# Will this change to a Trainium2 kernel pass its check?

The kernel runs 3 model parts in a row (whispe, codegen350, persimmon) on the 8 cores of one Trainium2 chip. It is written with Tile and Bass and kept as a source tree under src/, which a build step joins into one file. The check builds it, runs it in the instruction-level simulator with the race detector on, and compares the outputs with a reference. The source before the change passes.

## The change

~~~diff
--- a/src/codegen350/qkv.py
+++ b/src/codegen350/qkv.py
@@ -3,7 +3,7 @@
 from src.common.kit import ALU, BF, block, heads
 from src.common.stream import landed
 T0 = 3
-def project(K, b):
+def project(K, b, which=range(3)):
     S, m = K.sem, K.mem
     K.pe.wait_ge(*quadnorm.arrived(K, 3 + b))
     if b == 0:
@@ -13,8 +13,9 @@
         K.pe.wait_ge(S.rq, 2)
         K.pe.wait_ge(S.ve, 1)
     outs = (m.bank(2)[:, 0:256], m.bank(2)[:, 256:512], m.bank(3)[:, 0:256])
-    for out, w, name in zip(outs, (m.wq2, m.wk2, m.wv2), ("wq", "wk", "wv")):
-        K.pe.wait_ge(*landed(K, load(name)))
+    for x in which:
+        out, w = outs[x], (m.wq2, m.wk2, m.wv2)[x]
+        K.pe.wait_ge(*landed(K, load(("wq", "wk", "wv")[x])))
         for c in range(CHUNKS):
             ins = K.pe.matmul(out, lhsT=w[:, c, :], rhs=quadnorm.gathered(K, b, c), start=c == 0, stop=c == CHUNKS - 1)
         ins.then_inc(S.q, 1)
@@ -66,7 +67,6 @@
     K.act.copy(out=m.v[:, 2 * b : 2 * b + 2, :, 0:64], in_=out.rearrange("p (T h c) -> p T h c", T=2, h=2)).then_inc(S.ve, 1)
 def wait_heads(K):
     S = K.sem
-    K.pe.wait_ge(S.rr, 4)
     K.pe.wait_ge(S.aug, AUG0 + 8)
     K.pe.wait_ge(S.ve, 2)
 
--- a/src/common/arena.py
+++ b/src/common/arena.py
@@ -36,11 +36,11 @@
     ("swap", [128, 128], BF), ("s16", [128, 16], F32), ("s32", [128, 32], F32), ("half", [128, 1], F32),
     ("veca", [9, 256], BF), ("vecb", [24, 256], BF), ("cola", [128, 4, 9], F32), ("colb", [128, 4, 24], F32),
     ("bd12", [33, 1024], BF),
-    ("vecq", [128, 256], BF), ("spread", [128, 128], BF), ("tableq", [128, 4, 256], BF),
+    ("tableq", [128, 4, 256], BF),
     ("cos", [128, 512], BF), ("sin", [128, 512], BF), ("rcos", [128, 4, 16], BF), ("rsin", [128, 4, 16], BF),
     ("stat1", [128, 6, 2, 6], F32), ("mv1", [128, 6, 2], F32), ("rstd1", [128, 6], F32),
     ("qn", [128, 768], BF), ("kn", [128, 768], BF), ("qa", [128, 2, 768], BF), ("ka", [128, 2, 768], BF), ("v", [128, 6, 2, 65], BF),
-    ("mcol", [128, 2, 4], BF), ("pT", [128, 4, 2, 256], BF), ("rsum", [128, 4], F32),
+    ("mcol", [128, 2, 4], BF), ("mpart", [128, 2, 2], BF), ("pT", [128, 4, 2, 256], BF), ("rsum", [128, 4], F32),
     ("mix", [128, 5, 2, 128], BF), ("mixT", [128, 2, 256], BF), ("mixg", [32, 3, 8, 128], BF), ("mixgT", [128, 2, 8, 32], BF), ("xq", [128, 3, 256], BF), ("z", [128, 3, 256], F32),
     ("stat", [128, 6, 6], F32), ("mv", [128, 6, 2], F32), ("var", [128, 6], F32), ("rstd", [128, 6], F32),
     ("cent", [128, 2, 256], F32), ("hq", [128, 2, 256], BF), ("hT", [128, 6, 256], BF),
--- a/src/common/attention.py
+++ b/src/common/attention.py
@@ -28,7 +28,7 @@
     if A.causal:
         for h in range(2):
             K.pe.matmul(out[h][:, q0:top], lhsT=m.ident[:], rhs=m.mask_qk[:], start=False, stop=True).then_inc(S.sc, 1)
-    K.dve.wait_ge(S.sc, 4 * r + 2 * T + 2)
+    K.dve.wait_ge(S.sc, 4 * r + 2 * T - 2)
     width = 1024 if A.keys > 512 else 512
     step = (banks[1] - banks[0]) * 512 // width
     first = banks[0] * 512 // width
--- a/src/common/consts.py
+++ b/src/common/consts.py
@@ -1,4 +1,4 @@
-from src.common.kit import ALU, AX, BF, F32, row, rows_of
+from src.common.kit import ALU, AX, BF, F32, row
 def units(K):
     nc, m = K.nc, K.mem
     nc.gpsimd.memset(m.ident[:], 1.0)
@@ -24,10 +24,6 @@
         eng.memset(t[64:128].rearrange("p h t -> p (h t)").bitcast(F32), 0.0)
     nc.gpsimd.memset(m.ka[64:65, :, :], 1.0)
     nc.gpsimd.memset(m.v[:, :, :, 64:65], 1.0)
-    for a in range(4):
-        rows = rows_of(a)
-        unit = m.ident[rows, 32 * a : 32 * a + 4][0:4].unsqueeze(2).broadcast_to([4, 4, 32])
-        nc.gpsimd.tensor_copy(out=m.spread[rows][0:4].rearrange("p (j t) -> p j t", j=4), in_=unit)
 def vectors(K):
     nc, m, ins = K.nc, K.mem, K.ins
     w = lambda n: ins["whispe_" + n]
@@ -37,8 +33,6 @@
     load(m.veca[8:9, 0:128], row(w("b_q")))
     load(m.veca[8:9, 128:256], row(w("b_k")))
     load(m.bv1[:], row(w("b_v")))
-    for a, n in enumerate(("whispe_g_m", "whispe_b_m", "codegen350_g_a", "codegen350_b_a")):
-        load(m.vecq[rows_of(a)][0:4], ins[n].rearrange("(j c) -> j c", j=4))
     at = 0
     for n in ("whispe_b_up", "codegen350_b_up", "persimmon_b_up", "persimmon_g_m", "persimmon_b_m"):
         src = ins[n].rearrange("(r c) -> r c", c=256)
--- a/src/common/sems.py
+++ b/src/common/sems.py
@@ -2,12 +2,12 @@
 LOCAL = """
     st pw1 nrm tr hev hevv
     q qe aug
-    sc mx mr mq s2 ex av rs mix
+    sc sc0 mx mp mr mq s2 ex av rs mix
     mt mg zp zc
     dv cmb cmo vr pw hq tq hs
     up ge dn ea ev
     fo yq
-    col colv tab tp4 tq4
+    col colv tab
     rq sw t2 r1 rr vt vtt ve
     sq fa fu bc br be bs bu
     f3 y3
--- a/src/common/vectors.py
+++ b/src/common/vectors.py
@@ -1,11 +1,10 @@
-from src.common.kit import BF, rows_of
+from src.common.kit import BF
+from src.common.stream import landed
+from src.whispe.config import load
 def quad_tables(K):
-    S, m = K.sem, K.mem
     for a in range(4):
-        K.pe.matmul(m.bank(a)[:, 0:256], lhsT=m.spread[rows_of(a)][0:4], rhs=m.vecq[rows_of(a)][0:4], start=True, stop=True).then_inc(S.tp4, 1)
-    for a in (0, 2):
-        K.act.wait_ge(S.tp4, a + 2)
-        K.act.copy(out=m.tableq[:, a : a + 2, :], in_=m.bank(a, 2).rearrange("p (a c) -> p a c", a=2)[:, :, 0:256]).then_inc(S.tq4, 1)
+        for j in range(4):
+            K.dve.wait_ge(*landed(K, load(f"q{a}{j}")))
 def later_vectors(K):
     S, m = K.sem, K.mem
     out = m.bank(7).bitcast(BF)
--- a/src/schedule.py
+++ b/src/schedule.py
@@ -47,24 +47,20 @@
     qkv.project(K, 1)
     norm_in.gain(K, 2)
     keep(K, 1)
-    qkv.project(K, 2)
+    qkv.project_qk(K, 2)
+    qkv.first_scores(K, 0)
+    qkv.project_v(K, 2)
     keep(K, 2)
     exchange.hello(K)
     tables.widen(K)
-    K.pe.wait_ge(K.sem.hev, 20)
     K.pe.wait_ge(K.sem.hevv, 4)
-    K.pe.wait_ge(K.sem.qe, 8)
-    attention.score_half(K, A, 0, 0, 0)
+    qkv.first_scores(K, 1)
     K.pe.wait_ge(K.sem.qe, 9)
-    consts.warm(K, 8, 4)
-    attention.score_half(K, A, 0, 0, 1, banks=(4, 6), after=0)
-    K.pe.wait_ge(K.sem.mx, 2)
-    consts.warm(K, 8, 0)
-    vectors.quad_tables(K)
+    consts.warm(K, 12, 0)
     attention.maxima_row(K, A, 0, 0)
-    K.pe.wait_ge(K.sem.tq4, 2)
     attention.score_half(K, A, 1, 1, 0)
     vectors.later_vectors(K)
+    vectors.quad_tables(K)
     K.pe.wait_ge(K.sem.aug, 12)
 def stats(K, b):
     for i in (2 * b, 2 * b + 1):
@@ -106,7 +102,7 @@
     oproj.project(K, 1)
     quadnorm.combine(K, 1)
     oproj.finish(K, 1)
-    consts.warm(K, 24, 0)
+    consts.warm(K, 34, 0)
     for m in range(4):
         ffn1.up(K, 0, m)
         if m == 1:
@@ -154,8 +150,9 @@
         ffn1.deal(K, b, n)
 def codegen(K):
     A = second.HEADS
+    qkv2.project(K, 0, range(2))
     quadnorm.turn(K, 4, 1)
-    qkv2.project(K, 0)
+    qkv2.project(K, 0, range(2, 3))
     qkv2.take(K, 0)
     qkv2.rotate(K, 0)
     qkv2.turn_values(K, 0)
@@ -173,7 +170,7 @@
     out1.send(K, 1)
     ffn2.up(K, 1, 0)
     ffn2.gelu(K, 1, 0)
-    qkv2.wait_heads(K)
+    K.pe.wait_ge(K.sem.rr, 4)
     attention.score_half(K, A, 3, 1, 0)
     ffn2.up(K, 1, 1)
     ffn2.gelu(K, 1, 1)
@@ -182,6 +179,7 @@
     ffn2.up(K, 0, 1, tiles=(0,))
     attention.maxima_row(K, A, 3, 1)
     ffn2.up(K, 0, 1, tiles=(1,))
+    qkv2.wait_heads(K)
     attention.piece(K, A, 3, 1, 0)
     attention.piece(K, A, 3, 1, 1)
     K.pe.wait_ge(K.sem.ge, 18)
@@ -250,10 +248,12 @@
             ffn3.down_first(K, n, T)
             if n and T:
                 out3.add(K, n - 1)
-                out3.send(K, n - 1)
+                if n < 3:
+                    out3.send(K, n - 1)
             if n >= 2 and T:
                 out3.landed_on(K, K.dve, n - 2)
             ffn3.down(K, n, T)
+    out3.send(K, 2)
     out3.add(K, 3)
     out3.send(K, 3)
 def landed_rows(K, eng, folds, got):
--- a/src/whispe/config.py
+++ b/src/whispe/config.py
@@ -2,7 +2,10 @@
 NAME = "whispe_"
 BLOCKS, TILES, CHUNKS = 3, 6, 8
 HEADS = Attention(keys=768, causal=False, piece0={0: 0, 1: 6, 2: 12}, score_banks=(0, 2), mix_bank=6)
-LOADS = "x0 x1 wq x2 x3 wk wv x4 x5 wo0 wo1 wo2 wo3 xq0 xq1 xq2 xq3 wu0 wu1 wd0 wd1".split()
+LOADS = [
+    *"x0 x1 wq x2 x3 wk wv x4 x5 wo0 wo1 wo2 wo3".split(), *(f"q{a}{j}" for a in range(4) for j in range(4)),
+    *"xq0 xq1 xq2 xq3 wu0 wu1 wd0 wd1".split(),
+]
 def load(name):
     return LOADS.index(name)
 
--- a/src/whispe/loads.py
+++ b/src/whispe/loads.py
@@ -1,5 +1,5 @@
 import concourse.bass as bass
-from src.common.kit import quarter, rows_of
+from src.common.kit import quarter, row, rows_of
 from src.common.stream import by_chunk, chunked
 def first_loads(K):
     m, w = K.mem, lambda n: K.ins["whispe_" + n]
@@ -10,9 +10,11 @@
     m, w = K.mem, lambda n: K.ins["whispe_" + n]
     pid = K.sp.partition_id()
     mine = w("x").rearrange("(b s t) n -> s t b n", b=3, s=8)[bass.ds(pid, 1)].rearrange("o t b n -> (o t) b n")
+    tables = [K.ins[n] for n in ("whispe_g_m", "whispe_b_m", "codegen350_g_a", "codegen350_b_a")]
     wo, wu, wd = w("w_o").rearrange("(s p) n -> p s n", s=8), by_chunk(w("w_up")), w("w_down").rearrange("(k p) n -> p k n", p=128)
     return [
         *[(m.wo1[:, s : s + 2], wo[:, s : s + 2]) for s in range(0, 8, 2)],
+        *[(m.tableq[rows_of(j), a], row(v, 256 * j, 256).broadcast_to([32, 256])) for a, v in enumerate(tables) for j in range(4)],
         *[(m.xq[rows_of(j)], mine[:, :, quarter(j)]) for j in range(4)],
         *[(chunked(m.wu1[:])[:, j : j + 2], wu[:, j : j + 2]) for j in (0, 2)],
         *[(m.wd1[:, k : k + 2], wd[:, k : k + 2]) for k in (0, 2)],
--- a/src/whispe/oproj.py
+++ b/src/whispe/oproj.py
@@ -44,7 +44,5 @@
     quadnorm.read(K, b, m.z[:, b, :])
 def finish(K, b):
     m = K.mem
-    if b == 0:
-        K.dve.wait_ge(K.sem.tq4, 2)
     quadnorm.finish(K, b, m.z[:, b, :], m.tableq[:, 0, :], m.tableq[:, 1, :])
 
--- a/src/whispe/qkv.py
+++ b/src/whispe/qkv.py
@@ -1,4 +1,4 @@
-from src.common.kit import ACT, block, halves_first, heads
+from src.common.kit import ACT, ALU, AX, block, halves_first, heads
 from src.common.stream import landed
 from src.whispe.config import load
 from src.whispe.norm_in import wait_chunk
@@ -7,6 +7,9 @@
 def bank_v(K, b):
     return K.mem.bank(6 + b % 2)[:, 0:256]
 def project(K, b):
+    project_qk(K, b)
+    project_v(K, b)
+def project_qk(K, b):
     S, m, o = K.sem, K.mem, bank_qk(K, b)
     if b == 2:
         K.pe.wait_ge(S.qe, 3)
@@ -17,6 +20,8 @@
                 wait_chunk(K, b, c)
             ins = K.pe.matmul(o[:, 256 * x : 256 * x + 256], lhsT=w[:, c, :], rhs=m.h1[:, c, block(b)], start=c == 0, stop=c == 7)
         ins.then_inc(S.q, 1)
+def project_v(K, b):
+    S, m = K.sem, K.mem
     K.pe.wait_ge(*landed(K, load("wv")))
     for T in range(2):
         out, at = bank_v(K, b)[:, 128 * T : 128 * T + 128], 256 * b + 128 * T
@@ -42,4 +47,29 @@
     K.pool.wait_ge(S.qe, 3 * b + x + 1)
     for h in range(2):
         K.pool.tensor_copy(out=apart[0:64, h, block(b)], in_=dst[heads(h), block(b)]).then_inc(S.aug, 1)
+FIRST_BANKS = ((2, 3), (5, 7))
+def first_scores(K, part):
+    S, m = K.sem, K.mem
+    k0, k1 = ((0, 512), (512, 768))[part]
+    K.pe.wait_ge(S.qe, (6, 8)[part])
+    if part == 0:
+        K.pe.wait_ge(S.hev, 16)
+    for T in range(2):
+        if part:
+            K.pe.wait_ge(S.mp, T + 1)
+        for h in range(2):
+            ins = K.pe.matmul(
+                m.bank(FIRST_BANKS[T][h])[:, 0 : k1 - k0], lhsT=m.qn[heads(h), 128 * T : 128 * T + 128], rhs=m.kn[heads(h), k0:k1], start=True, stop=True
+            )
+        ins.then_inc(S.sc0, 1)
+    for T in range(2):
+        K.dve.wait_ge(S.sc0, 2 * part + T + 1)
+        a, b = FIRST_BANKS[T]
+        both = m.psum[:].rearrange("q (x k) -> q x k", k=512)[:, a : b + 1 : b - a, 0 : k1 - k0]
+        out = m.mcol[:, 0, T::2] if part else m.mpart[:, T]
+        K.dve.tensor_reduce(out=out, in_=both, axis=AX.X, op=ALU.max, negate=True).then_inc(S.mp, 1)
+    if part:
+        K.dve.wait_ge(S.mp, 4)
+        cols = m.mcol[:, 0, :].rearrange("q (h T) -> q T h", h=2)
+        K.dve.tensor_tensor(out=cols, in0=cols, in1=m.mpart[:], op=ALU.min).then_inc(S.mx, 4)
 
~~~

## Review

The change rewrites the first attention scores, the quad tables, several waits and the arena. The order of all engine programs is likely set in src/schedule.py. What stands in its first 80 lines, around the changed first scores?

~~~text
$ cat -n src/schedule.py | sed -n '1,80p'
1	from src.codegen350 import config as second
2	from src.codegen350 import ffn as ffn2
3	from src.codegen350 import loads as loads2
4	from src.codegen350 import norm as norm2
5	from src.codegen350 import out as out2
6	from src.codegen350 import qkv as qkv2
7	from src.codegen350 import tables
8	from src.common import attention, consts, exchange, quadnorm, stream, vectors
9	from src.common.exchange import SENT, SHARED
10	from src.persimmon import config as third
11	from src.persimmon import ffn as ffn3
12	from src.persimmon import fuse
13	from src.persimmon import loads as loads3
14	from src.persimmon import norm as norm3
15	from src.persimmon import out as out3
16	from src.whispe import config as first
17	from src.whispe import ffn as ffn1
18	from src.whispe import loads as loads1
19	from src.whispe import norm_in, oproj, qkv
20	from src.whispe import out as out1
21	def prelude(K):
22	    consts.vectors(K)
23	    consts.units(K)
24	    consts.masks(K)
25	    consts.first_columns(K)
26	def whispe_heads(K):
27	    A = first.HEADS
28	    K.act.preload_act_table_set("exp_and_others")
29	    consts.warm(K, 44, 6)
30	    stats(K, 0)
31	    for i in (0, 1):
32	        norm_in.normalize(K, i)
33	        norm_in.turn(K, i)
34	    consts.warm(K, 12, 6)
35	    stats(K, 1)
36	    norm_in.gain(K, 0)
37	    for i in (2, 3):
38	        norm_in.normalize(K, i)
39	        norm_in.turn(K, i)
40	    stats(K, 2)
41	    qkv.project(K, 0)
42	    norm_in.gain(K, 1)
43	    keep(K, 0)
44	    for i in (4, 5):
45	        norm_in.normalize(K, i)
46	        norm_in.turn(K, i)
47	    qkv.project(K, 1)
48	    norm_in.gain(K, 2)
49	    keep(K, 1)
50	    qkv.project(K, 2)
51	    keep(K, 2)
52	    exchange.hello(K)
53	    tables.widen(K)
54	    K.pe.wait_ge(K.sem.hev, 20)
55	    K.pe.wait_ge(K.sem.hevv, 4)
56	    K.pe.wait_ge(K.sem.qe, 8)
57	    attention.score_half(K, A, 0, 0, 0)
58	    K.pe.wait_ge(K.sem.qe, 9)
59	    consts.warm(K, 8, 4)
60	    attention.score_half(K, A, 0, 0, 1, banks=(4, 6), after=0)
61	    K.pe.wait_ge(K.sem.mx, 2)
62	    consts.warm(K, 8, 0)
63	    vectors.quad_tables(K)
64	    attention.maxima_row(K, A, 0, 0)
65	    K.pe.wait_ge(K.sem.tq4, 2)
66	    attention.score_half(K, A, 1, 1, 0)
67	    vectors.later_vectors(K)
68	    K.pe.wait_ge(K.sem.aug, 12)
69	def stats(K, b):
70	    for i in (2 * b, 2 * b + 1):
71	        norm_in.stats(K, i)
72	def keep(K, b):
73	    for x in range(3):
74	        qkv.keep(K, b, x)
75	def whispe_rounds(K):
76	    A = first.HEADS
77	    ahead = {(0, 1): (1, 1), (0, 4): (2, 0), (1, 1): (2, 1)}
78	    for b in range(3):
79	        for k in range(6):
80	            attention.piece(K, A, b, b, k)
~~~

The change alters a wait on the semaphore sc inside src/common/attention.py. Which engines raise and await sc, mx, mr and mq, and in what counts?

~~~text
$ cat -n src/common/attention.py | sed -n '1,80p'
1	from dataclasses import dataclass
2	from src.common.kit import ACT, ALU, AX, BF, block, heads
3	SCALE = 0.125
4	@dataclass(frozen=True)
5	class Attention:
6	    keys: int
7	    causal: bool
8	    piece0: dict
9	    score_banks: tuple
10	    mix_bank: int
11	    def chunks(self, b):
12	        return min(2 * b + 2, self.keys // 128) if self.causal else self.keys // 128
13	    def first(self, b, k):
14	        return max(0, 128 * k - 256 * b) if self.causal else 0
15	def score_half(K, A, r, b, T, banks=None, after=None):
16	    S, m, banks = K.sem, K.mem, banks or A.score_banks
17	    q0 = 256 * b + 128 * T
18	    top = q0 + 128 if A.causal else A.keys
19	    out = [m.bank(banks[h], 2 if A.keys > 512 else 1) for h in range(2)]
20	    K.pe.wait_ge(S.mx, 4 * r + 2 * T if after is None else after)
21	    spans = [(k, min(top, k + 512)) for k in range(0, top, 512)]
22	    for k0, k1 in spans:
23	        for h in range(2):
24	            last = not A.causal and k1 == top
25	            ins = K.pe.matmul(out[h][:, k0:k1], lhsT=m.qn[heads(h), q0 : q0 + 128], rhs=m.kn[heads(h), k0:k1], start=True, stop=not A.causal or k1 < top)
26	            if last:
27	                ins.then_inc(S.sc, 1)
28	    if A.causal:
29	        for h in range(2):
30	            K.pe.matmul(out[h][:, q0:top], lhsT=m.ident[:], rhs=m.mask_qk[:], start=False, stop=True).then_inc(S.sc, 1)
31	    K.dve.wait_ge(S.sc, 4 * r + 2 * T + 2)
32	    width = 1024 if A.keys > 512 else 512
33	    step = (banks[1] - banks[0]) * 512 // width
34	    first = banks[0] * 512 // width
35	    both = m.psum[:].rearrange("q (x k) -> q x k", k=width)[:, first : first + step + 1 : step, 0:top]
36	    K.dve.tensor_reduce(out=m.mcol[:, r % 2, T::2], in_=both, axis=AX.X, op=ALU.max, negate=True).then_inc(S.mx, 2)
37	def maxima_row(K, A, r, b, bank=None):
38	    S, m, n = K.sem, K.mem, A.piece0[r]
39	    out = m.bank(4 + n % 2 if bank is None else bank).bitcast(BF)[64:65, 0:512]
40	    K.pe.wait_ge(S.mx, 4 * r + 4)
41	    if n >= 2 and bank is None:
42	        K.pe.wait_ge(S.ex, n - 1)
43	    for i in range(4):
44	        ins = K.pe.transpose(out[:, 128 * i : 128 * i + 128], m.mcol[:, r % 2, i : i + 1], m.ident[:])
45	    ins.then_inc(S.mr, 1)
46	    K.act.wait_ge(S.mr, r + 1)
47	    K.act.copy(out=m.qa[64:65, :, block(b)], in_=out.rearrange("o (h q) -> o h q", h=2)).then_inc(S.mq, 1)
48	def piece(K, A, r, b, k):
49	    S, m, n, f = K.sem, K.mem, A.piece0[r] + k, A.first(b, k)
50	    bank = m.bank(4 + n % 2)
51	    if k == 0:
52	        K.pe.wait_ge(S.mq, r + 1)
53	    if n >= 2:
54	        K.pe.wait_ge(S.ex, n - 1)
55	    diagonal = A.causal and 128 * k >= 256 * b
56	    K.pe.matmul(bank[:, 0:256], lhsT=m.ident[:], rhs=m.qn[:, 0:256], start=True, stop=True)
57	    for h in range(2):
58	        at = 256 * h + f
59	        ins = K.pe.matmul(bank[:, at : 256 * h + 256], lhsT=m.ka[:, h, 128 * k : 128 * k + 128], rhs=m.qa[:, h, 256 * b + f : 256 * b + 256], start=True, stop=not diagonal)
60	        if diagonal:
61	            ins = K.pe.matmul(bank[:, at : at + 128], lhsT=m.ident[:], rhs=m.mask_kq[:], start=False, stop=True)
62	    ins.then_inc(S.s2, 1)
63	    K.act.wait_ge(S.s2, n + 1)
64	    if n >= 4:
65	        K.act.wait_ge(S.av, n - 3)
66	    both = bank.rearrange("k (h q) -> k h q", h=2)
67	    K.act.activation(out=m.pT[:, n % 4, :, f:256], in_=both[:, :, f:256], func=ACT.Exp, scale=SCALE).then_inc(S.ex, 1)
68	def values(K, A, r, b, k):
69	    S, m, n = K.sem, K.mem, A.piece0[r] + k
70	    bank = m.bank(A.mix_bank)
71	    K.pe.wait_ge(S.ex, n + 1)
72	    if k == 0 and r:
73	        K.pe.wait_ge(S.mix, r)
74	        if r == 4:
75	            K.pe.wait_ge(S.mg, 4)
76	    for T in range(2):
77	        if A.causal and 128 * k >= 256 * b + 128 * (T + 1):
78	            continue
79	        for h in range(2):
80	            ins = K.pe.matmul(
~~~

src/schedule.py lines 50 to 68 and src/common/attention.py lines 20 to 36 show the old order: waits for hev 20, hevv 4 and qe 8 stand before the first scores, and sc rises by 2 per half. Which banks and counts does src/whispe/qkv.py use before the change, and who evacuates them?

~~~text
$ cat -n src/whispe/qkv.py | sed -n '1,44p'
1	from src.common.kit import ACT, block, halves_first, heads
2	from src.common.stream import landed
3	from src.whispe.config import load
4	from src.whispe.norm_in import wait_chunk
5	def bank_qk(K, b):
6	    return K.mem.bank(4 + b % 2)
7	def bank_v(K, b):
8	    return K.mem.bank(6 + b % 2)[:, 0:256]
9	def project(K, b):
10	    S, m, o = K.sem, K.mem, bank_qk(K, b)
11	    if b == 2:
12	        K.pe.wait_ge(S.qe, 3)
13	    for x, (w, name) in enumerate(((m.wq1, "wq"), (m.wk1, "wk"))):
14	        K.pe.wait_ge(*landed(K, load(name)))
15	        for c in range(8):
16	            if x == 0:
17	                wait_chunk(K, b, c)
18	            ins = K.pe.matmul(o[:, 256 * x : 256 * x + 256], lhsT=w[:, c, :], rhs=m.h1[:, c, block(b)], start=c == 0, stop=c == 7)
19	        ins.then_inc(S.q, 1)
20	    K.pe.wait_ge(*landed(K, load("wv")))
21	    for T in range(2):
22	        out, at = bank_v(K, b)[:, 128 * T : 128 * T + 128], 256 * b + 128 * T
23	        K.pe.matmul(out, lhsT=m.ones[0:1, 0:128], rhs=m.bv1[:], start=True, stop=False)
24	        for c in range(8):
25	            ins = K.pe.matmul(out, lhsT=m.h1[:, c, at : at + 128], rhs=m.wv1[:, c, :], start=False, stop=c == 7)
26	    ins.then_inc(S.q, 1)
27	def keep(K, b, x):
28	    S, m = K.sem, K.mem
29	    K.act.wait_ge(S.q, 3 * b + max(x + 1, 2))
30	    if x == 2:
31	        K.act.copy(out=m.v[:, 2 * b : 2 * b + 2, :, 0:64], in_=bank_v(K, b).rearrange("p (T h c) -> p T h c", T=2, h=2)).then_inc(S.qe, 1)
32	        return
33	    dst, apart = ((m.qn, m.qa), (m.kn, m.ka))[x]
34	    bias = m.cola[:, 2 + x, 8:9]
35	    out = dst[:, block(b)]
36	    src = bank_qk(K, b)[:, 256 * x : 256 * x + 256]
37	    if x == 0:
38	        out, src = halves_first(out), src.rearrange("q (s T p) -> q s T p", s=8, T=2)
39	    K.act.activation(out=out, in_=src, func=ACT.Identity, bias=bias).then_inc(S.qe, 1)
40	    if b == 0:
41	        K.pool.wait_ge(S.pw1, 6)
42	    K.pool.wait_ge(S.qe, 3 * b + x + 1)
43	    for h in range(2):
44	        K.pool.tensor_copy(out=apart[0:64, h, block(b)], in_=dst[heads(h), block(b)]).then_inc(S.aug, 1)
~~~

src/common/attention.py lines 37 to 47 show maxima_row waiting for mx and writing row 64 of qa. The new scores use banks 2, 3, 5 and 7. Which banks does src/whispe/norm_in.py use, and which counts of hev and hevv close them?

~~~text
$ cat -n src/whispe/norm_in.py | sed -n '1,53p'
1	from src.common.kit import ACT, ALU, BF, EPS, block
2	from src.common.stream import landed
3	from src.whispe.config import load
4	def stats(K, i):
5	    S, m = K.sem, K.mem
6	    st, mv, rstd = m.stat1[:, i], m.mv1[:, i, :], m.rstd1[:, i : i + 1]
7	    K.dve.wait_ge(*landed(K, load(f"x{i}")))
8	    for g in range(2):
9	        ins = K.dve.bn_stats(out=st[:, g, :], in_=m.x[:, i, 512 * g : 512 * g + 512])
10	    ins.then_inc(S.dv, 1)
11	    K.dve.wait_ge(S.dv, 2 * i + 1)
12	    K.dve.bn_aggr(out=mv, in_=st.rearrange("p g s -> p (g s)")).then_inc(S.dv, 1)
13	    K.dve.wait_ge(S.dv, 2 * i + 2)
14	    K.dve.tensor_scalar(out=rstd, in0=mv[:, 1:2], scalar1=EPS, scalar2=None, op0=ALU.add).then_inc(S.st, 1)
15	    K.pool.wait_ge(S.st, i + 1)
16	    K.pool.tensor_tensor(out=rstd, in0=rstd, in1=m.half[:], op=ALU.pow).then_inc(S.pw1, 1)
17	def normalize(K, i):
18	    S, m = K.sem, K.mem
19	    K.dve.wait_ge(S.pw1, i + 1)
20	    x = m.x[:, i, :]
21	    K.dve.tensor_scalar(out=x, in0=x, scalar1=m.mv1[:, i, 0:1], scalar2=m.rstd1[:, i : i + 1], op0=ALU.subtract, op1=ALU.mult).then_inc(S.nrm, 1)
22	def turned(K, b):
23	    return K.mem.bank(2 * (b % 2), 2).bitcast(BF).rearrange("p (c t) -> p c t", c=8)
24	def turn(K, i):
25	    S, m, b = K.sem, K.mem, i // 2
26	    K.pe.wait_ge(S.nrm, i + 1)
27	    if b == 2 and i % 2 == 0:
28	        K.pe.wait_ge(S.hev, 8)
29	    for c in range(8):
30	        j, u = divmod(c, 2)
31	        at = 128 * (i % 2)
32	        ins = K.pe.transpose(turned(K, b)[:, c, at : at + 128], m.x[:, i, 256 * j + u : 256 * (j + 1) : 2], m.ident[:])
33	    ins.then_inc(S.tr, 1)
34	def gain(K, b):
35	    S, m = K.sem, K.mem
36	    engines = (K.act,) if b < 2 else (K.act, K.dve)
37	    for eng in engines:
38	        eng.wait_ge(S.tr, 2 * b + 2)
39	    for c in range(8):
40	        j, u = divmod(c, 2)
41	        g, bias = m.cola[:, u, j : j + 1], m.cola[:, u, 4 + j : 5 + j]
42	        out, src = m.h1[:, c, block(b)], turned(K, b)[:, c, :]
43	        if b == 2 and c >= 4:
44	            K.dve.tensor_scalar(out=out, in0=src, scalar1=g, scalar2=bias, op0=ALU.mult, op1=ALU.add).then_inc(S.hevv, 1)
45	        else:
46	            K.act.activation(out=out, in_=src, func=ACT.Identity, scale=g, bias=bias).then_inc(S.hev, 1)
47	def wait_chunk(K, b, c):
48	    if b < 2:
49	        K.pe.wait_ge(K.sem.hev, 8 * b + c + 1)
50	    elif c >= 4:
51	        K.pe.wait_ge(K.sem.hevv, c - 3)
52	    else:
53	        K.pe.wait_ge(K.sem.hev, 16 + c + 1)
~~~

The lines show banks 2, 3, 5 and 7 freed by hev 16 and qe 6. The quad tables now come by sixteen loads in the middle of the list in src/whispe/config.py. How does src/common/stream.py derive a semaphore and a count from a load index, and can sixteen more loads change other counts?

~~~text
$ cat -n src/common/stream.py | sed -n '1,17p'
1	from src.common.sems import RING
2	def stream(K, first, loads, depth=RING):
3	    ring = K.sem.ring
4	    for k, (dst, src, *gates) in enumerate(loads, first):
5	        for gate in gates:
6	            K.sp.wait_ge(*gate)
7	        if k >= RING:
8	            K.sp.wait_ge(ring[k % RING], 16 * (k // RING))
9	        if k >= depth and depth < RING:
10	            K.sp.wait_ge(ring[(k - depth) % RING], 16 * ((k - depth) // RING + 1))
11	        K.sp.dma_start(out=dst, in_=src).then_inc(ring[k % RING], 16)
12	def landed(K, k):
13	    return K.sem.ring[k % RING], 16 * (k // RING + 1)
14	def by_chunk(ap):
15	    return ap.rearrange("(j p u) n -> p j u n", j=4, u=2)
16	def chunked(t):
17	    return t.rearrange("p (j u) n -> p j u n", u=2)
~~~

src/common/stream.py lines 2 to 13 derive the ring semaphore and its count from the number k of a load. The edits of src/schedule.py reach the codegen section. Which orders do lines 155 to 234 set on the PE for the scores of rounds 3 and 4?

~~~text
$ cat -n src/schedule.py | sed -n '155,234p'
155	def codegen(K):
156	    A = second.HEADS
157	    quadnorm.turn(K, 4, 1)
158	    qkv2.project(K, 0)
159	    qkv2.take(K, 0)
160	    qkv2.rotate(K, 0)
161	    qkv2.turn_values(K, 0)
162	    ffn2.up(K, 0, 0)
163	    ffn2.gelu(K, 0, 0)
164	    for c in (5, 6, 7):
165	        fuse.chunk(K, c)
166	    K.pool.wait_ge(*quadnorm.arrived(K, 4))
167	    deal1(K, 2)
168	    K.pe.wait_ge(K.sem.rq, 2)
169	    K.pe.wait_ge(K.sem.ve, 1)
170	    consts.warm(K, 16, 2)
171	    heads2(K, 1)
172	    out1.send(K, 0)
173	    out1.send(K, 1)
174	    ffn2.up(K, 1, 0)
175	    ffn2.gelu(K, 1, 0)
176	    qkv2.wait_heads(K)
177	    attention.score_half(K, A, 3, 1, 0)
178	    ffn2.up(K, 1, 1)
179	    ffn2.gelu(K, 1, 1)
180	    K.act.preload_act_table_set("exp_and_others")
181	    attention.score_half(K, A, 3, 1, 1)
182	    ffn2.up(K, 0, 1, tiles=(0,))
183	    attention.maxima_row(K, A, 3, 1)
184	    ffn2.up(K, 0, 1, tiles=(1,))
185	    attention.piece(K, A, 3, 1, 0)
186	    attention.piece(K, A, 3, 1, 1)
187	    K.pe.wait_ge(K.sem.ge, 18)
188	    K.pe.wait_ge(K.sem.hs, 5)
189	    attention.score_half(K, A, 4, 0, 0, banks=(0, 6))
190	    attention.piece(K, A, 3, 1, 2)
191	    attention.values(K, A, 3, 1, 0)
192	    attention.piece(K, A, 3, 1, 3)
193	    attention.values(K, A, 3, 1, 1)
194	    attention.score_half(K, A, 4, 0, 1, banks=(0, 6))
195	    attention.values(K, A, 3, 1, 2)
196	    attention.values(K, A, 3, 1, 3)
197	    ffn2.mixed(K, 1)
198	    attention.maxima_row(K, A, 4, 0, bank=0)
199	    out1.add(K, 2)
200	    ffn2.down_first(K, 1)
201	    attention.piece(K, A, 4, 0, 0)
202	    attention.piece(K, A, 4, 0, 1)
203	    ffn2.turn_mix(K, 1)
204	    pieces2(K, 1)
205	    K.pool.wait_ge(K.sem.r_p[3][1], exchange.HERE)
206	    out1.send(K, 2)
207	    attention.values(K, A, 4, 0, 0)
208	    attention.values(K, A, 4, 0, 1)
209	    ffn2.mixed(K, 0)
210	    ffn2.gelu(K, 0, 1)
211	    ffn2.down_first(K, 0)
212	    ffn2.turn_mix(K, 0)
213	    out2.add(K, 1)
214	    norm3.read(K)
215	    for T in range(2):
216	        ffn2.down(K, 0, 0, T)
217	    quadnorm.combine(K, 5)
218	    norm3.finish(K)
219	    ffn2.down(K, 0, 1, 0)
220	    quadnorm.turn(K, 5, 2)
221	    ffn2.down(K, 0, 1, 1)
222	    for n in range(2):
223	        ffn2.deal(K, 0, n)
224	    out2.send(K, 1)
225	def heads2(K, b):
226	    qkv2.project(K, b)
227	    qkv2.take(K, b)
228	    qkv2.rotate(K, b)
229	    qkv2.turn_values(K, b)
230	def pieces2(K, b):
231	    for n in range(2):
232	        for T in range(2):
233	            ffn2.down(K, b, n, T)
234	        ffn2.deal(K, b, n)
~~~

The change splits project of src/codegen350/qkv.py into parts and drops the wait for rr from wait_heads. Which banks, waits and semaphore counts stand in that file?

~~~text
$ cat -n src/codegen350/qkv.py | sed -n '1,71p'
1	from src.codegen350.config import AUG0, CHUNKS, Q0, load
2	from src.common import quadnorm
3	from src.common.kit import ALU, BF, block, heads
4	from src.common.stream import landed
5	T0 = 3
6	def project(K, b):
7	    S, m = K.sem, K.mem
8	    K.pe.wait_ge(*quadnorm.arrived(K, 3 + b))
9	    if b == 0:
10	        K.pe.wait_ge(S.ea, 6)
11	        K.pe.wait_ge(S.ev, 6)
12	    else:
13	        K.pe.wait_ge(S.rq, 2)
14	        K.pe.wait_ge(S.ve, 1)
15	    outs = (m.bank(2)[:, 0:256], m.bank(2)[:, 256:512], m.bank(3)[:, 0:256])
16	    for out, w, name in zip(outs, (m.wq2, m.wk2, m.wv2), ("wq", "wk", "wv")):
17	        K.pe.wait_ge(*landed(K, load(name)))
18	        for c in range(CHUNKS):
19	            ins = K.pe.matmul(out, lhsT=w[:, c, :], rhs=quadnorm.gathered(K, b, c), start=c == 0, stop=c == CHUNKS - 1)
20	        ins.then_inc(S.q, 1)
21	def take(K, b):
22	    S, m = K.sem, K.mem
23	    if b:
24	        K.act.wait_ge(S.sw, 2)
25	        K.act.wait_ge(S.t2, T0 + 2)
26	        K.act.wait_ge(S.vtt, 1)
27	    for x in range(2):
28	        K.act.wait_ge(S.q, Q0 + 3 * b + 2)
29	        K.act.copy(out=m.turn_q[:, x, :], in_=m.bank(2)[:, 256 * x : 256 * x + 256]).then_inc(S.rq, 1)
30	    K.act.wait_ge(S.q, Q0 + 3 * b + 3)
31	    K.act.copy(out=m.turn_v[:], in_=m.bank(3)[:, 0:256]).then_inc(S.vt, 1)
32	def rotate(K, b):
33	    S, m = K.sem, K.mem
34	    if b == 0:
35	        K.pool.wait_ge(S.colv, 2)
36	        K.dve.wait_ge(S.colv, 2)
37	    else:
38	        K.pe.wait_ge(S.r1, 2)
39	        K.pool.wait_ge(S.aug, AUG0 + 4)
40	    for x in range(2):
41	        n = 2 * b + x
42	        K.pe.wait_ge(S.rq, n + 1)
43	        K.pe.matmul(m.bank(4 + x)[:, 0:256], lhsT=m.swap[:], rhs=m.turn_q[:, x, :], start=True, stop=True).then_inc(S.sw, 1)
44	        K.pool.wait_ge(S.rq, n + 1)
45	        K.pool.tensor_tensor(out=m.turn_2[:, x, :], in0=m.turn_q[:, x, :], in1=m.cos[:, block(b)], op=ALU.mult).then_inc(S.t2, 1)
46	        K.dve.wait_ge(S.sw, n + 1)
47	        K.dve.tensor_tensor(out=m.turn_1[:, x, :], in0=m.bank(4 + x)[:, 0:256], in1=m.sin[:, block(b)], op=ALU.mult).then_inc(S.r1, 1)
48	        K.dve.wait_ge(S.r1, n + 1)
49	        K.dve.wait_ge(S.t2, T0 + n + 1)
50	        K.dve.tensor_tensor(out=(m.qn, m.kn)[x][:, block(b)], in0=m.turn_1[:, x, :], in1=m.turn_2[:, x, :], op=ALU.add).then_inc(S.rr, 1)
51	    K.pool.wait_ge(S.t2, T0 + 2 * b + 2)
52	    for x, (src, dst) in enumerate(((m.qn, m.qa), (m.kn, m.ka))):
53	        K.pool.wait_ge(S.rr, 2 * b + x + 1)
54	        for h in range(2):
55	            K.pool.tensor_copy(out=dst[0:64, h, block(b)], in_=src[heads(h), block(b)]).then_inc(S.aug, 1)
56	def turn_values(K, b):
57	    S, m = K.sem, K.mem
58	    out = m.bank(3).bitcast(BF)[:, 512:768]
59	    K.pe.wait_ge(S.vt, b + 1)
60	    if b:
61	        K.pe.wait_ge(S.ve, 1)
62	    for T in range(2):
63	        ins = K.pe.transpose(out[:, 128 * T : 128 * T + 128], m.turn_v[:, 128 * T : 128 * T + 128], m.ident[:])
64	    ins.then_inc(S.vtt, 1)
65	    K.act.wait_ge(S.vtt, b + 1)
66	    K.act.copy(out=m.v[:, 2 * b : 2 * b + 2, :, 0:64], in_=out.rearrange("p (T h c) -> p T h c", T=2, h=2)).then_inc(S.ve, 1)
67	def wait_heads(K):
68	    S = K.sem
69	    K.pe.wait_ge(S.rr, 4)
70	    K.pe.wait_ge(S.aug, AUG0 + 8)
71	    K.pe.wait_ge(S.ve, 2)
~~~

Open hazards: score banks of round 3 against ve, ring offsets of later loads. Which values of LOADS, HEADS, Q0 and AUG0 do the config files hold?

~~~text
$ grep -rnE 'LOADS|HEADS =|AUG0|Q0|FIRST|def row|def rows_of|RING|def quarter|return ap|def load|PIECES' src
src/schedule.py:150:    for n, T in ffn1.PIECES:
src/common/kit.py:11:def row(vec, first=0, count=None):
src/common/kit.py:18:def quarter(j, width=256):
src/common/kit.py:20:def rows_of(j):
src/common/kit.py:23:    return ap.rearrange("q (T s p) -> q s T p", T=2, s=8)
src/common/stream.py:1:from src.common.sems import RING
src/common/stream.py:2:def stream(K, first, loads, depth=RING):
src/common/stream.py:7:        if k >= RING:
src/common/stream.py:8:            K.sp.wait_ge(ring[k % RING], 16 * (k // RING))
src/common/stream.py:9:        if k >= depth and depth < RING:
src/common/stream.py:10:            K.sp.wait_ge(ring[(k - depth) % RING], 16 * ((k - depth) // RING + 1))
src/common/stream.py:11:        K.sp.dma_start(out=dst, in_=src).then_inc(ring[k % RING], 16)
src/common/stream.py:13:    return K.sem.ring[k % RING], 16 * (k // RING + 1)
src/common/stream.py:15:    return ap.rearrange("(j p u) n -> p j u n", j=4, u=2)
src/common/sems.py:1:RING = 8
src/common/sems.py:27:        self.ring = [tc.alloc_semaphore(f"ring{i}") for i in range(RING)]
src/whispe/config.py:4:HEADS = Attention(keys=768, causal=False, piece0={0: 0, 1: 6, 2: 12}, score_banks=(0, 2), mix_bank=6)
src/whispe/config.py:5:LOADS = "x0 x1 wq x2 x3 wk wv x4 x5 wo0 wo1 wo2 wo3 xq0 xq1 xq2 xq3 wu0 wu1 wd0 wd1".split()
src/whispe/config.py:6:def load(name):
src/whispe/config.py:7:    return LOADS.index(name)
src/whispe/ffn.py:4:PIECES = ((0, 0), (0, 1), (1, 0), (1, 1))
src/whispe/ffn.py:25:    for n, T in PIECES:
src/whispe/loads.py:9:def loads(K):
src/persimmon/config.py:1:from src.codegen350.config import LOADS as SECOND
src/persimmon/config.py:2:from src.whispe.config import LOADS as FIRST
src/persimmon/config.py:4:CHUNKS, TILES, PIECES = 8, 8, 4
src/persimmon/config.py:7:LOADS = [*(f"wu{c}" for c in range(16)), *(f"wd{k}{n}" for k in range(8) for n in range(2)), "bd"]
src/persimmon/config.py:8:def load(name):
src/persimmon/config.py:9:    return len(FIRST) + len(SECOND) + LOADS.index(name)
src/persimmon/loads.py:5:def loads(K):
src/build.py:158:def load(name):
src/codegen350/config.py:2:from src.whispe.config import LOADS as BEFORE
src/codegen350/config.py:6:HEADS = Attention(keys=512, causal=True, piece0={3: 18, 4: 22}, score_banks=(2, 3), mix_bank=7)
src/codegen350/config.py:7:LOADS = "wq wk wv wo wu0 wu1 wu2 wu3 wd0 wd1 wd2 wd3".split()
src/codegen350/config.py:8:Q0 = 9
src/codegen350/config.py:9:AUG0 = 12
src/codegen350/config.py:10:def load(name):
src/codegen350/config.py:11:    return len(BEFORE) + LOADS.index(name)
src/codegen350/tables.py:1:from src.codegen350.config import AUG0
src/codegen350/tables.py:5:    K.pool.wait_ge(S.aug, AUG0)
(46 lines in all)
~~~

src/codegen350/config.py line 6 gives score_banks (2, 3), and turn_values copies bank 3 bytes 1024 to 1535 by ACT into v, raising ve; score_half(3,1,0) writes columns 0 to 383 of banks 2 and 3. Does ffn2.up, standing on the PE between them, wait for anything that ACT raises after that copy?

~~~text
$ cat -n src/codegen350/ffn.py | sed -n '1,53p'
1	from src.codegen350.config import CHUNKS, HEADS, ROUND, load
2	from src.common import ffn, quadnorm
3	from src.common.attention import mix
4	from src.common.kit import BF, halves_first
5	from src.common.stream import landed
6	NUMBER = {(0, 0): 12, (1, 0): 14, (1, 1): 16, (0, 1): 18}
7	GELUS = {0: (14, 20), 1: (16, 18)}
8	def up(K, b, pair, tiles=(0, 1)):
9	    if (b, pair) == (0, 0):
10	        for j in range(4):
11	            K.pe.wait_ge(*landed(K, load(f"wu{j}")))
12	    for e in tiles:
13	        ffn.up(K, NUMBER[b, pair] + e, 2 * pair + e, K.mem.wu2, CHUNKS, lambda c: quadnorm.gathered(K, b, c))
14	def gelu(K, b, pair):
15	    K.act.wait_ge(K.sem.dn, 12)
16	    for e in range(2):
17	        m = 2 * pair + e
18	        ffn.gelu(K, NUMBER[b, pair] + e, K.mem.colb[:, 2 + e, 2 + pair : 3 + pair], K.mem.hid[:, b, m, :])
19	def turn_mix(K, b):
20	    S, m, r = K.sem, K.mem, ROUND[b]
21	    out = m.bank(HEADS.mix_bank).bitcast(BF)[:, 640:896]
22	    K.pe.wait_ge(S.mix, r + 1)
23	    for T in range(2):
24	        ins = K.pe.transpose(out[:, 128 * T : 128 * T + 128], m.mix[:, r, T, :], m.ident[:])
25	    ins.then_inc(S.mt, 1)
26	    K.act.wait_ge(S.mt, r + 1)
27	    K.act.copy(out=halves_first(m.mixT[:, b, :]), in_=out.rearrange("q (s T p) -> q s T p", s=8, T=2)).then_inc(S.mg, 1)
28	def mixed(K, b):
29	    mix(K, HEADS, ROUND[b], b)
30	def terms(K, b):
31	    return [(K.mem.hid[:, b, k, :], K.mem.wd2[:, k, :]) for k in range(4)], [(K.mem.mixT[:, b, :], K.mem.wo2)]
32	def down_first(K, b):
33	    i, hidden = ROUND[b], terms(K, b)[0]
34	    if i == 3:
35	        for name in ("wo", "wd0", "wd1", "wd2", "wd3"):
36	            K.pe.wait_ge(*landed(K, load(name)))
37	    for pair in range(2):
38	        K.pe.wait_ge(K.sem.ge, GELUS[b][pair])
39	        for T in range(2):
40	            ffn.down(K, i, 0, T, hidden[2 * pair : 2 * pair + 2], start=pair == 0, stop=False)
41	def down(K, b, n, T):
42	    S, mem, i = K.sem, K.mem, ROUND[b]
43	    if (n, T) == (0, 0):
44	        K.pe.wait_ge(S.mg, i + 1)
45	    if (i, n, T) == (3, 1, 0):
46	        K.pe.wait_ge(S.ex, 24)
47	    hidden, mixed_rows = terms(K, b)
48	    ffn.down(K, i, n, T, mixed_rows if n == 0 else hidden + mixed_rows, start=n > 0)
49	    sent = [((S.sent_p0, 64), (S.sent_p1, 32))[b]] if n == 0 else []
50	    ffn.keep(K, i, n, T, mem.part[:, b, T, 512 * n : 512 * n + 512], sent)
51	def deal(K, b, n):
52	    S, mem, i, half = K.sem, K.mem, ROUND[b], slice(512 * n, 512 * n + 512)
53	    ffn.deal(K, i, n, mem.pe[:, b, :, half], mem.part[:, b, :, half], S.r_p[i][n], (S.sent_p0, S.sent_p1)[b])
~~~

The lines show that codegen's up calls ffn.up of src/common/ffn.py with numbers 14 and 15 for (1, 0); its own waits are for landed weights and no ve. The wait inside the common part decides. Which ge count does ffn.up await, and which bank does it use?

~~~text
$ cat -n src/common/ffn.py | sed -n '1,38p'
1	from src.common.exchange import deal_rows
2	from src.common.kit import ACT, halves_first
3	def slot_of(K, t):
4	    return K.mem.bank(t % 4 // 2)[:, 256 * (t % 2) : 256 * (t % 2) + 256]
5	def up(K, t, m, weight, chunks, rhs):
6	    S = K.sem
7	    if t >= 4 and t % 2 == 0:
8	        K.pe.wait_ge(S.ge, t - 2)
9	    for c in range(chunks):
10	        ins = K.pe.matmul(slot_of(K, t), lhsT=weight[:, c, 128 * m : 128 * m + 128], rhs=rhs(c), start=c == 0, stop=c == chunks - 1)
11	    ins.then_inc(S.up, 1)
12	def gelu(K, t, bias, hid):
13	    K.act.wait_ge(K.sem.up, t + 2 - t % 2)
14	    K.act.activation(out=halves_first(hid), in_=slot_of(K, t), func=ACT.Gelu_apprx_tanh, bias=bias).then_inc(K.sem.ge, 1)
15	def down(K, i, n, T, terms, start=True, stop=True):
16	    S, d = K.sem, 4 * i + 2 * n + T
17	    e = d // 2
18	    if e >= 2 and start:
19	        K.pe.wait_ge((S.ea, S.ev)[T], e - 1)
20	    for k, (l, r) in enumerate(terms):
21	        ins = K.pe.matmul(
22	            K.mem.bank(2 + d % 4), lhsT=l[:, 128 * T : 128 * T + 128], rhs=r[:, 512 * n : 512 * n + 512],
23	            start=start and k == 0, stop=stop and k == len(terms) - 1,
24	        )
25	    if stop:
26	        ins.then_inc(S.dn, 1)
27	def keep(K, i, n, T, dst, sent=()):
28	    S, d = K.sem, 4 * i + 2 * n + T
29	    eng = (K.act, K.dve)[T]
30	    for gate in sent:
31	        eng.wait_ge(*gate)
32	    eng.wait_ge(S.dn, d + 1)
33	    (K.act.copy if T == 0 else K.dve.tensor_copy)(out=dst, in_=K.mem.bank(2 + d % 4)).then_inc((S.ea, S.ev)[T], 1)
34	def deal(K, i, n, dst, src, arrival, sent):
35	    S, e = K.sem, 2 * i + n
36	    K.pool.wait_ge(S.ea, e + 1)
37	    K.pool.wait_ge(S.ev, e + 1)
38	    deal_rows(K, dst, src, arrival, sent)
~~~

src/common/ffn.py line 8 makes number 14 await ge 12 alone, so nothing read so far orders ACT's read of bank 3 in turn_values before score_half(3,1,0) writes it. For round 3, out1.send(K, 0) and out1.send(K, 1) also stand between turn_values and the scores. Do these sends give PE a wait on ACT?

~~~text
$ cat -n src/whispe/out.py | sed -n '1,8p'
1	from src.common import fold
2	from src.common.kit import block
3	def add(K, b):
4	    fold.fold(K, b, b, 0)
5	    K.dve.wait_ge(K.sem.zc, b + 1)
6	    fold.output_rows(K, b, K.mem.z[:, b, :])
7	def send(K, b):
8	    fold.send_rows(K, b, K.y0[block(b), :] if b < 2 else K.y0b[:, :])
~~~

src/whispe/out.py lines 7 and 8 hand the send to fold.send_rows and show no wait themselves. On which engine does src/common/fold.py put send_rows, and does it hold any PE wait?

~~~text
$ cat -n src/common/fold.py | sed -n '1,22p'
1	from src.common.exchange import HERE, place_rows
2	from src.common.kit import ALU, quarter, rows_of
3	def fold(K, f, slot, at):
4	    S, m, out = K.sem, K.mem, K.mem.bank(6)[:, 0:256]
5	    if f:
6	        K.pe.wait_ge(S.yq, f)
7	        K.pe.wait_ge(S.hs, f + 3 if f < 3 else f + 2)
8	    for j in range(4):
9	        K.pe.matmul(out[rows_of(j)], lhsT=m.ones[at : at + 1, 0:32], rhs=m.bd12[at : at + 1, quarter(j)], start=True, stop=False)
10	    for n in range(2):
11	        K.pe.wait_ge(S.r_p[f][n], HERE)
12	        for T in range(2):
13	            for j in (2 * n, 2 * n + 1):
14	                t = K.pe.matmul(out[rows_of(j)], lhsT=m.sel[:, T, :], rhs=m.pe[:, slot, T, quarter(j)], start=False, stop=T == 1)
15	    t.then_inc(S.fo, 1)
16	def output_rows(K, f, residual):
17	    S, m = K.sem, K.mem
18	    K.dve.wait_ge(S.fo, f + 1)
19	    K.dve.tensor_tensor(out=m.y[:, f, :], in0=m.bank(6)[:, 0:256], in1=residual, op=ALU.add).then_inc(S.yq, 1)
20	def send_rows(K, f, dst):
21	    K.pool.wait_ge(K.sem.yq, f + 1)
22	    place_rows(K, dst, K.mem.y[:, f, :], K.sem.r_y[f])
~~~

src/common/fold.py lines 20 to 22 put send_rows behind a Pool wait for yq; those lines hold no PE wait. For round 3 the lines read leave bank 3 between ACT and the PE without order. Does the check on the changed kernel report that pair, or another fault?

## Verdict

1. The change moves wait_heads (aug, ve 2) behind score_half(3,1,0) and keeps just rr 4 before it.
2. First scores: banks 2 and 3 are freed by hev 16, banks 5 and 7 by qe 6; the second part waits mp 1 and mp 2. mx still ends at 4; sc is 4r+2T-2, since round 0 uses sc0. This hazard is closed.
3. tableq: sixteen loads; DVE waits for each before finish; later indices follow len(BEFORE) and len(FIRST). This hazard is closed.
4. Weightiest: turn_values(1) has ACT copy bank 3 into v and raise ve to 2 (src/codegen350/qkv.py lines 58 to 66).
5. score_half(3,1,0) writes columns 0 to 383 of bank 3, score_banks (2, 3); the copy reads bf16 512 to 767, which is fp32 256 to 383. ve 2 ordered them before.
6. Now the PE passes rr 4 (DVE, rotate), ge 12 for number 14 (src/common/ffn.py line 8) and mx 12; none follows that ACT copy. The sends wait on Pool.
7. The pair is unordered: data race.

Forecast: data race.

## The check

~~~text
tile_stack_whispe_codegen350_persimmon.py: 33 modules, 1400 lines
E   concourse.bass_interp.WorkerRaceCondition: Worker process crashed during simulation: 1 (exit code 1), 2 (exit code 1), 3 (exit code 1), 4 (exit code 1), 5 (exit code 1), 6 (exit code 1), 7 (exit code 1), 8 (exit code 1)
E   Worker 1 raised bass_rust.PsumBankConflict: PSUM bank conflict (core 0): PE WRITE(banks) and the earlier Activation READ(banks) both use PSUM bank 3, partitions 0-31, and nothing orders them: the earlier instruction is Activation instruction #106 and engine PE is only synchronized with Activation instructions through #105. Two engines may not access one 2048-byte PSUM bank within the same 32-partition quadrant at the same time, reads included and whether or not their bytes overlap (here partitions 0-127 on Activation and 0-127 on PE): the bank is one single-ported RAM per partition and the hardware does not arbitrate. On trn2 the NEFF runs to completion and NRT reports TRAINIUM_NC_ERROR_TYPE_PSUM_COLLISION (NRT_EXEC_COMPLETED_WITH_ERR, code 1004), a colliding read can return corrupted data and a colliding Activation or DVE write is mostly dropped; measured for every pairing of a PE write, an Activation read or write and a DVE read or write in one block, clean across quadrants and across banks. Order the two with a semaphore wait, or put them on different banks. (neuron-cc's sched
E   Prior Instruction I-1989 : ACT TensorCopy wait:S[vtt]>=2 out=[dt.bfloat16@timed_kernel/v_148_set+260:[[780, 128], [65, 4], [1, 64]]] in=[dt.bfloat16@banks_set+3584:[[8192, 128], [1, 256]]]  update:S[ve]++1 layer=timed_kernel
E   Current Instruction I-2019 :  PE Matmult out=[dt.float32@banks_set+1536:[[4096, 128], [1, 384]]] in=[dt.bfloat16@timed_kernel/kn_145_set+49152:[[768, 64], [1, 384]], dt.bfloat16@timed_kernel/qn_144_set+49408:[[768, 64], [1, 128]]] start_tensor_calc=True stop_tensor_calc=False tile_size=(64, 128) tile_position=(64, 0)  layer=timed_kernel
E   Prior READ AP: PhysicalAccessPattern(ap=[[8192, 128], [1, 256]], offset=3584, dtype=dt.bfloat16, dynamic_ap_info=None, memref='banks', memsetref='banks_set', shape_register=None, bass_ap=None)
E   Current WRITE AP: PhysicalAccessPattern(ap=[[4096, 128], [1, 384]], offset=1536, dtype=dt.float32, dynamic_ap_info=None, memref='banks', memsetref='banks_set', shape_register=None, bass_ap=None)
E   Prior Instruction Traceback:
E     File "test_sim_stack_whispe_codegen350_persimmon.py", line 1161, in test_tile_stack_whispe_codegen350_persimmon
E       _rtest()
E     File "test_sim_stack_whispe_codegen350_persimmon.py", line 867, in test_tile_stack_whispe_codegen350_persimmon
E       _ret = tile_stack_whispe_codegen350_persimmon_kernel(tc, ins, outs)
E     File "src/main.py:24, in tile_stack_whispe_codegen350_persimmon_kernel
E       schedule__layers(K)
E     File "src/schedule.py:287, in schedule__layers
E       schedule__codegen(K)
E     File "src/schedule.py:168, in schedule__codegen
E       schedule__heads2(K, 1)
E     File "src/schedule.py:227, in schedule__heads2
E       codegen350_qkv__turn_values(K, b)
E     File "src/codegen350/qkv.py:67, in codegen350_qkv__turn_values
E       K.act.copy(out=m.v[:, 2 * b : 2 * b + 2, :, 0:64], in_=out.rearrange("p (T h c) -> p T h c", T=2, h=2)).then_inc(S.ve, 1)
E   Current Instruction Traceback:
E     File "test_sim_stack_whispe_codegen350_persimmon.py", line 1161, in test_tile_stack_whispe_codegen350_persimmon
E       _rtest()
E     File "test_sim_stack_whispe_codegen350_persimmon.py", line 867, in test_tile_stack_whispe_codegen350_persimmon
E       _ret = tile_stack_whispe_codegen350_persimmon_kernel(tc, ins, outs)
E     File "src/main.py:24, in tile_stack_whispe_codegen350_persimmon_kernel
E       schedule__layers(K)
E     File "src/schedule.py:287, in schedule__layers
E       schedule__codegen(K)
E     File "src/schedule.py:174, in schedule__codegen
E       common_attention__score_half(K, A, 3, 1, 0)
E     File "src/common/attention.py:25, in common_attention__score_half
E       ins = K.pe.matmul(out[h][:, k0:k1], lhsT=m.qn[common_kit__heads(h), q0 : q0 + 128], rhs=m.kn[common_kit__heads(h), k0:k1], start=True, stop=not A.causal or k1 < top)
E   (The other workers' errors are in this exception's `raised`, and on stderr.)
1 failed
~~~

## Finding the cause

The output names the predicted pair: ACT I-1989, waiting vtt 2 and raising ve, against PE matmul I-2019 of score_half(3,1,0), both in bank 3. A patch would restore ve 2 ahead of the scores. Where do the waits on rr, ve and aug, and calls of wait_heads, now stand in src/?

~~~text
$ grep -rnE '(sem|S)\.(rr|ve|aug), |wait_heads' src
src/schedule.py:64:    K.pe.wait_ge(K.sem.aug, 12)
src/schedule.py:166:    K.pe.wait_ge(K.sem.ve, 1)
src/schedule.py:173:    K.pe.wait_ge(K.sem.rr, 4)
src/schedule.py:182:    qkv2.wait_heads(K)
src/whispe/qkv.py:49:        K.pool.tensor_copy(out=apart[0:64, h, block(b)], in_=dst[heads(h), block(b)]).then_inc(S.aug, 1)
src/persimmon/norm.py:7:    K.pool.wait_ge(K.sem.aug, 20)
src/codegen350/tables.py:5:    K.pool.wait_ge(S.aug, AUG0)
src/codegen350/qkv.py:14:        K.pe.wait_ge(S.ve, 1)
src/codegen350/qkv.py:40:        K.pool.wait_ge(S.aug, AUG0 + 4)
src/codegen350/qkv.py:51:        K.dve.tensor_tensor(out=(m.qn, m.kn)[x][:, block(b)], in0=m.turn_1[:, x, :], in1=m.turn_2[:, x, :], op=ALU.add).then_inc(S.rr, 1)
src/codegen350/qkv.py:54:        K.pool.wait_ge(S.rr, 2 * b + x + 1)
src/codegen350/qkv.py:56:            K.pool.tensor_copy(out=dst[0:64, h, block(b)], in_=src[heads(h), block(b)]).then_inc(S.aug, 1)
src/codegen350/qkv.py:62:        K.pe.wait_ge(S.ve, 1)
src/codegen350/qkv.py:67:    K.act.copy(out=m.v[:, 2 * b : 2 * b + 2, :, 0:64], in_=out.rearrange("p (T h c) -> p T h c", T=2, h=2)).then_inc(S.ve, 1)
src/codegen350/qkv.py:68:def wait_heads(K):
src/codegen350/qkv.py:70:    K.pe.wait_ge(S.aug, AUG0 + 8)
src/codegen350/qkv.py:71:    K.pe.wait_ge(S.ve, 2)
~~~

The grep shows src/schedule.py line 173 waiting rr 4 before the scores and line 182 calling wait_heads, where src/codegen350/qkv.py line 71 holds ve 2. The patch puts ve 2 beside rr 4 and leaves aug behind the scores. Does the check accept that order, or does another pair appear?

The message names ACT I-1989, the copy of turn_values(1) at src/codegen350/qkv.py line 67 (waits vtt 2, raises ve), which reads bank 3, and PE I-2019, the matmul of score_half(3,1,0) at src/common/attention.py line 25, which writes bank 3, since score_banks is (2, 3). The change moved qkv2.wait_heads, with its wait for ve 2, to src/schedule.py line 182, behind the scores, and kept rr 4 alone at line 173. rr is raised by DVE in rotate, line 51, and does not follow that copy; number 14 of ffn.up waits for ge 12, before it. So the PE is synchronized with ACT through #105, while the copy is #106: one instruction short.

~~~diff
--- a/src/schedule.py
+++ b/src/schedule.py
@@ -171,6 +171,7 @@
     ffn2.up(K, 1, 0)
     ffn2.gelu(K, 1, 0)
     K.pe.wait_ge(K.sem.rr, 4)
+    K.pe.wait_ge(K.sem.ve, 2)
     attention.score_half(K, A, 3, 1, 0)
     ffn2.up(K, 1, 1)
     ffn2.gelu(K, 1, 1)
~~~

The PE holds score_half(3,1,0) until ACT has copied bank 3, so the conflict should go. The wait for aug stays behind the scores, as the change intended. The kernel likely passes, as the other hazards that were followed were closed, apart from place_rows, which was not read.

~~~text
tile_stack_whispe_codegen350_persimmon.py: 33 modules, 1401 lines
Relative error of output 0 in the simulator: 3.332e-03
Relative error of output 1 in the simulator: 4.743e-03
Relative error of output 2 in the simulator: 5.691e-03
1 passed
~~~

## Why

The change moved qkv2.wait_heads in src/schedule.py, and with it the PE wait for ve 2, behind score_half(3,1,0), leaving rr 4 ahead. In src/codegen350/qkv.py, turn_values(1) has ACT copy values out of PSUM bank 3 and raise ve to 2; the scores have the PE write bank 3, the copied bytes included. Reaching rr 4, ge 12 and mx 12 does not depend on that copy. The run stopped on this pair with PsumBankConflict: the PE was synchronized with ACT through #105, the copy being #106. Adding the PE wait for ve 2 after rr 4 was the sole edit, and the check passed with aug still behind the scores. For these scores, the kernel passed with rr 4 and ve 2 ahead and failed with rr 4 but not ve 2 ahead.

Read before the verdict: src/schedule.py:1-80, src/common/attention.py:1-80, src/whispe/qkv.py:1-44, src/whispe/norm_in.py:1-53, src/common/stream.py:1-17, src/schedule.py:155-234, src/codegen350/qkv.py:1-71, src/codegen350/ffn.py:1-53, src/common/ffn.py:1-38, src/whispe/out.py:1-8, src/common/fold.py:1-22.
